# Will this change to a Trainium2 kernel pass its check?

The kernel runs 3 model parts in a row (gptneo, yuan, nllbd) on the 8 cores of one Trainium2 chip. It is written with Tile and Bass and kept as a source tree under src/, which a build step joins into one file. The check builds it, runs it in the instruction-level simulator with the race detector on, and compares the outputs with a reference. The source before the change passes.

## The change

~~~diff
--- a/src/common/bias.py
+++ b/src/common/bias.py
@@ -1,4 +1,5 @@
 def make(k):
+    k.pool.wait_ge(k.sem["qkv_pe"], 3)
     k.pool.tensor_copy(
         k.at["pick"][:, :, :], k.at["ident"][0:8, 0:8].unsqueeze(2).broadcast_to([8, 8, 128])
     ).then_inc(k.sem["pick"], 1)
--- a/src/gptneo/finish.py
+++ b/src/gptneo/finish.py
@@ -10,28 +10,27 @@
     for r in range(8):
         mm = k.pe.matmul(acc, at["perm"][:, :], at["parts"][:, r, :], start=False, stop=r == 7)
     mm.then_inc(sem["sum_pe"], 1)
-    k.act.wait_ge(sem["sum_pe"], 1)
-    k.act.activation(at["y0"][:, :], acc, ACT.Copy).then_inc(sem["sum_act"], 1)
-    k.act.wait_ge(sem["sum_act"], 1)
+    k.dve.wait_ge(sem["sum_pe"], 1)
+    k.dve.tensor_copy(at["y0"][:, :], acc).then_inc(sem["sum_dve"], 1)
+    k.act.wait_ge(sem["sum_dve"], 1)
     k.act.activation(
         at["y0sq"][:, :], at["y0"][:, :], ACT.Square, accum_out=at["msg0"][:, 128:129]
     ).then_inc(sem["sum_act"], 1)
-    k.pe.wait_ge(sem["sum_act"], 1)
+    k.pe.wait_ge(sem["sum_dve"], 1)
     for i in range(2):
         k.pe.transpose(
             k.bank16(5)[:, i * 128 : i * 128 + 128], at["y0"][:, i::2], at["ident"][:, :]
         ).then_inc(sem["sum_pe"], 1)
     k.dve.wait_ge(sem["small"], 16 * SMALL)
     k.dve.tensor_copy(at["g_next32"][:, :], at["g_next"][:, :]).then_inc(sem["sum_dve"], 1)
-    k.dve.wait_ge(sem["sum_dve"], 1)
+    k.dve.wait_ge(sem["sum_dve"], 2)
     k.dve.wait_ge(sem["sum_pe"], 3)
     for i in range(2):
         k.dve.tensor_scalar(
             at["msg0"][:, i * 64 : i * 64 + 64].bitcast(BF16), k.bank16(5)[:, i * 128 : i * 128 + 128],
             at["g_next32"][:, i : i + 1], None, op0=OP.mult,
         ).then_inc(sem["sum_dve"], 1)
-    k.pool.wait_ge(sem["sum_act"], 2)
-    k.pool.wait_ge(sem["sum_dve"], 3)
+    k.pool.wait_ge(sem["sum_act"], 1)
+    k.pool.wait_ge(sem["sum_dve"], 4)
     exchange.gather(k, at["msgs0"][:, :, :], at["msg0"][:, :], "got_y0t")
-    exchange.gather(k, at["y0_all"][:, :, :], at["y0"][:, :], "got_y0")
 
--- a/src/nllbd/load.py
+++ b/src/nllbd/load.py
@@ -17,11 +17,12 @@
     return out + [(k.at[n][:, :, :], tiles(k, n), None) for n in ("w_ck", "w_cv")]
 def loads(k):
     out = [(k.at["w_att"][:, i, :, :], tiles(k, n), ("sc_pe", 2)) for i, n in enumerate(("w_q", "w_k", "w_v", "w_cq"))]
+    quiet = ("got_y1", 16)
     for i, n in enumerate(("w_o", "w_co")):
         src = k.ins[f"nllbd_{n}"][:, :].rearrange("(t p) n -> p t n", p=128)
-        out += [(k.at["w_out"][:, i, t, :], src[:, t, :], None) for t in range(8)]
+        out += [(k.at["w_out"][:, i, t, :], src[:, t, :], quiet) for t in range(8)]
     up = tiles(k, "w_up")
-    out += [(k.at["w_up3"][:, t : t + 2, :], up[:, t : t + 2, :], None) for t in (0, 2, 4, 6)]
+    out += [(k.at["w_up3"][:, t : t + 2, :], up[:, t : t + 2, :], ("got_mix3", 16)) for t in (0, 2, 4, 6)]
     down = k.ins["nllbd_w_down"][:, :].rearrange("(t p) n -> p t n", p=128)
     return out + [(k.at["w_down3"][:, t, :], down[:, t, :], None) for t in range(4)]
 
--- a/src/nllbd/memory.py
+++ b/src/nllbd/memory.py
@@ -8,14 +8,15 @@
         k.pe.wait_ge(sem[f"ring{i % RING}"], LOAD * (i // RING + 1))
     k.pe.wait_ge(sem["small3"], 16 * SMALL)
     k.pe.wait_ge(sem["pick"], 1)
-    k.pe.wait_ge(sem["kt_act"], 16)
-    k.pe.wait_ge(sem["kt_dve"], 16)
+    k.pe.wait_ge(sem["soft_act0"], 2)
+    k.pe.wait_ge(sem["soft_act1"], 2)
+    k.pe.wait_ge(sem["soft_dve0"], 8)
     for a in range(3):
         if a == 2:
             k.pe.wait_ge(sem["mem_act"], 1)
-        pe.transposes(k, 6 + a % 2, [at["mem"][:, a, t::8] for t in range(8)]).then_inc(sem["mem_pe"], 1)
+        pe.transposes(k, a % 2, [at["mem"][:, a, t::8] for t in range(8)]).then_inc(sem["mem_pe"], 1)
         out = at["memt"][:, :, a * 128 : a * 128 + 128]
-        tile = k.bank16(6 + a % 2).rearrange("p (t n) -> p t n", t=8)
+        tile = k.bank16(a % 2).rearrange("p (t n) -> p t n", t=8)
         if a % 2:
             k.dve.wait_ge(sem["mem_pe"], a + 1)
             k.dve.tensor_copy(out, tile).then_inc(sem["mem_dve"], 1)
@@ -25,7 +26,7 @@
     k.pe.wait_ge(sem["mem_act"], 2)
     k.pe.wait_ge(sem["mem_dve"], 1)
     everything = slice(0, 128)
-    keys = k.bank[5][:, 0:384]
+    keys = k.bank[4][:, 0:384]
     pe.chain(k, keys, [(at["w_ck"][:, t, :], at["memt"][:, t, :]) for t in range(8)], stop=False, skip_group_check=True)
     for a in range(3):
         row = bias.along_partitions(k, at["own3"], 4, everything)
@@ -34,12 +35,12 @@
     for a in range(3):
         pairs = [(at["memt"][:, t, a * 128 : a * 128 + 128], at["w_cv"][:, t, :]) for t in range(8)]
         pairs.append(bias.along_columns(k, at["own3"], 5, everything))
-        mm = pe.chain(k, k.bank[7][:, a * 128 : a * 128 + 128], pairs)
+        mm = pe.chain(k, k.bank[5][:, a * 128 : a * 128 + 128], pairs)
     mm.then_inc(sem["mem_pe"], 1)
     k.act.wait_ge(sem["mem_pe"], 4)
     k.act.activation(at["kct"][:, :], keys, ACT.Copy).then_inc(sem["mem_act"], 1)
     k.dve.wait_ge(sem["mem_pe"], 5)
-    k.dve.tensor_copy(at["vc"][:, :], k.bank[7][:, 0:384]).then_inc(sem["mem_dve"], 1)
+    k.dve.tensor_copy(at["vc"][:, :], k.bank[5][:, 0:384]).then_inc(sem["mem_dve"], 1)
     k.dve.wait_ge(sem["small3"], 16 * SMALL)
     k.dve.tensor_copy(at["gb3f"][:, :, :], at["gb3"][:, :, :]).then_inc(sem["mem_dve"], 1)
 
--- a/src/schedule.py
+++ b/src/schedule.py
@@ -17,30 +17,32 @@
 def gptneo_layer(k):
     stream.batch(k, "rows", load.rows(k), k.act)
     stream.batch(k, "small", load.small(k), k.act)
-    stream.batch(k, "cos", yuan_load.small(k), k.act)
-    stream.batch(k, "small3", nllbd_load.small(k), k.act)
     loads = load.loads(k) + yuan_load.projections(k) + yuan_load.keys(k) + nllbd_load.memory(k)
     stream.feed(k, 0, loads + yuan_load.values(k) + nllbd_load.loads(k))
     consts.make(k)
     norm.emit(k)
+    stream.batch(k, "cos", yuan_load.small(k), k.pool)
+    stream.batch(k, "small3", nllbd_load.small(k), k.pool)
     consts.later(k)
     up.emit(k)
     down.emit(k)
-    keys.emit(k, 0, 8)
     finish.emit(k)
 def yuan_layer(k):
-    keys.emit(k, 8, 16)
     project.emit(k)
     rotate.emit(k)
-    keys.emit(k, 16, 32)
-    k.pool.wait_ge(k.sem["qkv_pe"], 3)
     bias.make(k)
     consts.causal(k, nllbd.NEG)
-    scores.emit(k, 0)
-    scores.emit(k, 1)
+    stream.batch(k, "w_o", yuan_load.w_o(k), k.pool)
+    exchange.gather(k, k.at["y0_all"][:, :, :], k.at["y0"][:, :], "got_y0")
+    for n in range(34):
+        if n < 32:
+            keys.emit(k, n)
+        if n >= 2:
+            scores.emit(k, n - 2)
+        if n == 20:
+            soft.emit(k, 0)
+    soft.emit(k, 1)
     memory.emit(k)
-    soft.emit(k, 0)
-    soft.emit(k, 1)
     for h in range(2):
         values.emit(k, h)
     output.emit(k)
--- a/src/yuan/keys.py
+++ b/src/yuan/keys.py
@@ -1,19 +1,18 @@
 from src.common import pe
 from src.common.names import ACT, LOAD, RING
-from src.yuan import config, load
-def emit(k, first, last):
-    at, sem = k.at, k.sem
-    for n in range(first, last):
-        i = config.KEY_LOADS + n
-        k.pe.wait_ge(sem[f"ring{i % RING}"], LOAD * (i // RING + 1))
-        k.pe.wait_ge(sem["kt_dve" if n % 2 else "kt_act"], n // 2)
-        tiles = [at["kv"][:, n, r * 128 : r * 128 + 128] for r in range(8)]
-        pe.transposes(k, 6 + n % 2, tiles).then_inc(sem["kt_pe"], 1)
-        if n % 2:
-            k.dve.wait_ge(sem["kt_pe"], n + 1)
-            k.dve.tensor_copy(at["kt"][:, n, :], k.bank16(7)).then_inc(sem["kt_dve"], 1)
-        else:
-            k.act.wait_ge(sem["kt_pe"], n + 1)
-            k.act.activation(at["kt"][:, n, :], k.bank16(6), ACT.Copy).then_inc(sem["kt_act"], 1)
-            load.w_o(k, n // 2)
+from src.yuan import config
+def emit(k, n):
+    at, sem, i = k.at, k.sem, config.KEY_LOADS + n
+    k.pe.wait_ge(sem[f"ring{i % RING}"], LOAD * (i // RING + 1))
+    k.pe.wait_ge(sem["kt_dve" if n % 2 else "kt_act"], n // 2)
+    tiles = [at["kv"][:, n, r * 128 : r * 128 + 128] for r in range(8)]
+    pe.transposes(k, 6 + n % 2, tiles).then_inc(sem["kt_pe"], 1)
+    out = at["kt"][:, n, :].rearrange("p (f r c) -> p f r c", f=8, r=8)
+    tile = k.bank16(6 + n % 2).rearrange("p (r c f) -> p f r c", f=8, r=8)
+    if n % 2:
+        k.dve.wait_ge(sem["kt_pe"], n + 1)
+        k.dve.tensor_copy(out, tile).then_inc(sem["kt_dve"], 1)
+    else:
+        k.act.wait_ge(sem["kt_pe"], n + 1)
+        k.act.activation(out, tile, ACT.Copy).then_inc(sem["kt_act"], 1)
 
--- a/src/yuan/load.py
+++ b/src/yuan/load.py
@@ -19,6 +19,7 @@
         (k.at["cos"][:, 64:128], k.ins["yuan_cos"][0:1, :].partition_broadcast(128)),
         (k.at["sin"][:, :], k.ins["yuan_sin"][0:1, :].partition_broadcast(128)),
     ]
-def w_o(k, t):
-    k.act.dma_start(k.at["w_o"][:, t, :], k.ins["yuan_w_o"][t * 128 : t * 128 + 128, :]).then_inc(k.sem["w_o"], 16)
+def w_o(k):
+    src = k.ins["yuan_w_o"][:, :].rearrange("(t p) n -> p t n", p=128)
+    return [(k.at["w_o"][:, t : t + 4, :], src[:, t : t + 4, :]) for t in (0, 4, 8, 12)]
 
--- a/src/yuan/output.py
+++ b/src/yuan/output.py
@@ -4,7 +4,7 @@
     at, sem = k.at, k.sem
     k.pool.wait_ge(sem["mix_act"], 2)
     exchange.gather(k, at["mixes"][:, :, :], at["mixt"][:, :], "got_mix")
-    k.pe.wait_ge(sem["w_o"], 16 * 16)
+    k.pe.wait_ge(sem["w_o"], 16 * 4)
     k.pe.wait_ge(sem["qkv_act"], 1)
     acc = k.bank[4][:, 0:256]
     k.pe.matmul(acc, at["unperm"][:, :], at["y0"][:, :], start=True, stop=False)
--- a/src/yuan/scores.py
+++ b/src/yuan/scores.py
@@ -1,16 +1,17 @@
 from src.yuan import rotate
-def emit(k, h):
-    at, sem = k.at, k.sem
-    k.pe.wait_ge(sem["rot_dve"], rotate.SPREAD)
-    k.pe.wait_ge(sem["kt_act"], 8 * h + 8)
-    k.pe.wait_ge(sem["kt_dve"], 8 * h + 8)
-    for m in range(32):
-        block = at["kt"][:, 16 * h + m // 2, :].rearrange("p (r c) -> p r c", r=8)
+def emit(k, n):
+    at, sem, h, g = k.at, k.sem, n // 16, n % 16
+    if n == 0:
+        k.pe.wait_ge(sem["rot_dve"], rotate.SPREAD)
+    k.pe.wait_ge(sem["kt_dve" if n % 2 else "kt_act"], n // 2 + 1)
+    for m in (2 * g, 2 * g + 1):
         for j in range(4):
+            f = 2 * j + m % 2
             mm = k.pe.matmul(
-                k.bank[h][32 * j : 32 * j + 32, 0:128].rearrange("p (r c) -> p r c", r=8),
-                at["spread"][:, 4 * h + j, m * 32 : m * 32 + 32], block[:, :, 2 * j + m % 2 :: 8],
+                k.bank[h][32 * j : 32 * j + 32, 0:128],
+                at["spread"][:, 4 * h + j, m * 32 : m * 32 + 32], at["kt"][:, n, f * 128 : f * 128 + 128],
                 start=m == 0, stop=m == 31, tile_position=(0, 32 * j),
             )
-    mm.then_inc(sem["sc_pe"], 1)
+    if g == 15:
+        mm.then_inc(sem["sc_pe"], 1)
 
~~~

## Review

The change itself moves banks, semaphore counts, DMA queues and engine order. In what order does src/schedule.py emit the stages, and on which engines do its batches run?

~~~text
$ cat -n src/schedule.py | sed -n '1,80p'
1	from src.common import bias, consts, exchange, stream
2	from src.gptneo import down, finish, load, norm, up
3	from src.nllbd import attend, memory, merge, mlp, project as nllbd_project
4	from src.nllbd import config as nllbd
5	from src.nllbd import finish as nllbd_finish
6	from src.nllbd import load as nllbd_load
7	from src.nllbd import norm as nllbd_norm
8	from src.yuan import keys, output, project, rotate, scores, soft, values
9	from src.yuan import load as yuan_load
10	def store(k):
11	    flat = [k.at[f"y{i}_all"][:, :, :].rearrange("p a c -> p (a c)") for i in range(3)]
12	    rows = k.outs[0][:, :].rearrange("(g j i) c -> j g i c", j=4, i=2)
13	    for j in range(4):
14	        k.act.dma_start(rows[j, :, :, :], flat[0][32 * j : 32 * j + 32, :])
15	    k.sp.dma_start(k.outs[2][:, :], flat[2])
16	    k.sp.dma_start(k.outs[1][:, :], flat[1])
17	def gptneo_layer(k):
18	    stream.batch(k, "rows", load.rows(k), k.act)
19	    stream.batch(k, "small", load.small(k), k.act)
20	    stream.batch(k, "cos", yuan_load.small(k), k.act)
21	    stream.batch(k, "small3", nllbd_load.small(k), k.act)
22	    loads = load.loads(k) + yuan_load.projections(k) + yuan_load.keys(k) + nllbd_load.memory(k)
23	    stream.feed(k, 0, loads + yuan_load.values(k) + nllbd_load.loads(k))
24	    consts.make(k)
25	    norm.emit(k)
26	    consts.later(k)
27	    up.emit(k)
28	    down.emit(k)
29	    keys.emit(k, 0, 8)
30	    finish.emit(k)
31	def yuan_layer(k):
32	    keys.emit(k, 8, 16)
33	    project.emit(k)
34	    rotate.emit(k)
35	    keys.emit(k, 16, 32)
36	    k.pool.wait_ge(k.sem["qkv_pe"], 3)
37	    bias.make(k)
38	    consts.causal(k, nllbd.NEG)
39	    scores.emit(k, 0)
40	    scores.emit(k, 1)
41	    memory.emit(k)
42	    soft.emit(k, 0)
43	    soft.emit(k, 1)
44	    for h in range(2):
45	        values.emit(k, h)
46	    output.emit(k)
47	def nllbd_layer(k):
48	    at, sem = k.at, k.sem
49	    x = at["y1_all"][:, 0:4, :].rearrange("p a c -> p (a c)")
50	    k.dve.wait_ge(sem["got_y1"], exchange.ALL)
51	    k.pe.wait_ge(sem["got_y1"], exchange.ALL)
52	    k.pe.wait_ge(sem["causal"], 2)
53	    nllbd_norm.emit(k, 0, x)
54	    nllbd_project.own(k)
55	    k.pe.wait_ge(sem["proj_act"], 1)
56	    k.pe.wait_ge(sem["proj_dve"], 1)
57	    attend.emit(k, 0, at["qkt"][:, 0:128], at["qkt"][:, 128:256], [at["v3"]], at["mixt3"][:, :], at["mixes3"][:, :, :], "got_mix3")
58	    merge.emit(k, 0, at["mixes3"], "got_mix3", x, at["x2"])
59	    nllbd_norm.emit(k, 1, at["x2"])
60	    nllbd_project.cross(k)
61	    k.pe.wait_ge(sem["proj_act"], 2)
62	    vc = [at["vc"][:, j * 128 : j * 128 + 128] for j in range(3)]
63	    attend.emit(k, 1, at["qct"][:, :], at["kct"][:, :], vc, at["mixtc"][:, :], at["mixesc"][:, :, :], "got_mixc")
64	    merge.emit(k, 1, at["mixesc"], "got_mixc", at["x2"], at["x3"])
65	    nllbd_finish.own_columns(k)
66	    nllbd_norm.emit(k, 2, at["x3"])
67	    mlp.up(k)
68	    mlp.down(k)
69	    nllbd_finish.emit(k)
70	def run(k):
71	    with k.tc.tile_critical(name="layers"):
72	        gptneo_layer(k)
73	        yuan_layer(k)
74	        nllbd_layer(k)
75	        k.pool.wait_ge(k.sem["sent"], 9 * exchange.SENT)
76	        k.sp.wait_ge(k.sem["got_y0"], exchange.ALL)
77	        k.sp.wait_ge(k.sem["got_y1"], exchange.ALL)
78	        k.sp.wait_ge(k.sem["got_y2"], exchange.ALL)
79	        for name in ("y0_all", "y1_all", "y2_all"):
80	            k.sp.clobber_nop([k.sp.lower_ap(k.at[name][:, :, :])])
~~~

src/schedule.py lines 17-74 gave the stage order. How do batch and feed issue loads and honour the third element of a load?

~~~text
$ cat -n src/common/stream.py | sed -n '1,12p'
1	from src.common.names import LOAD, RING
2	AHEAD = 6
3	def feed(k, first, loads):
4	    for i, (dst, src, gate) in enumerate(loads, first):
5	        if gate:
6	            k.sp.wait_ge(k.sem[gate[0]], gate[1])
7	        if i >= AHEAD:
8	            k.sp.wait_ge(k.sem[f"ring{(i - AHEAD) % RING}"], LOAD * ((i - AHEAD) // RING + 1))
9	        k.sp.dma_start(dst, src).then_inc(k.sem[f"ring{i % RING}"], LOAD)
10	def batch(k, sem, loads, engine):
11	    for dst, src in loads:
12	        engine.dma_start(dst, src).then_inc(k.sem[sem], 16)
~~~

src/common/stream.py lines 2-9 showed feed waits its gate on SP and six loads back. By the diff, the nllbd loads of w_out and w_up3 gain guards on got_y1 and got_mix3. What does src/nllbd/load.py hold before the change, and where does each list of loads wait?

~~~text
$ cat -n src/nllbd/load.py | sed -n '1,26p'
1	from src.nllbd import config
2	def small(k):
3	    vec = lambda n: k.ins[f"nllbd_{n}"][:]
4	    out = []
5	    for u, n in enumerate(config.NORMS):
6	        out.append((k.at["gb3"][:, 2 * u, :], vec(f"g_{n}").rearrange("(p t) -> p t", t=8)))
7	        out.append((k.at["gb3"][:, 2 * u + 1, :], vec(f"b_{n}").rearrange("(p t) -> p t", t=8)))
8	    out += [(k.at["own3"][i : i + 1, :], vec(n).unsqueeze(0)) for i, n in enumerate(config.OWN)]
9	    out += [(k.at["wide3"][i : i + 1, :], vec(n).unsqueeze(0)) for i, n in enumerate(config.WIDE)]
10	    return out + [(k.at["up3"][:, :], vec("b_up").rearrange("(j n) -> j n", n=128))]
11	SMALL = 16
12	def tiles(k, n, t=8):
13	    return k.ins[f"nllbd_{n}"][:, :].rearrange("(p t) n -> p t n", t=t)
14	def memory(k):
15	    mem = k.ins["nllbd_mem"][:, :].rearrange("(p a) c -> p a c", a=3)
16	    out = [(k.at["mem"][:, a, :], mem[:, a, :], ("qkv_pe", 3)) for a in range(3)]
17	    return out + [(k.at[n][:, :, :], tiles(k, n), None) for n in ("w_ck", "w_cv")]
18	def loads(k):
19	    out = [(k.at["w_att"][:, i, :, :], tiles(k, n), ("sc_pe", 2)) for i, n in enumerate(("w_q", "w_k", "w_v", "w_cq"))]
20	    for i, n in enumerate(("w_o", "w_co")):
21	        src = k.ins[f"nllbd_{n}"][:, :].rearrange("(t p) n -> p t n", p=128)
22	        out += [(k.at["w_out"][:, i, t, :], src[:, t, :], None) for t in range(8)]
23	    up = tiles(k, "w_up")
24	    out += [(k.at["w_up3"][:, t : t + 2, :], up[:, t : t + 2, :], None) for t in (0, 2, 4, 6)]
25	    down = k.ins["nllbd_w_down"][:, :].rearrange("(t p) n -> p t n", p=128)
26	    return out + [(k.at["w_down3"][:, t, :], down[:, t, :], None) for t in range(4)]
~~~

The schedule interleaves keys.emit, scores.emit and soft.emit. What does src/yuan/soft.py do per half, on which engines, banks and semaphores?

~~~text
$ cat -n src/yuan/soft.py | sed -n '1,43p'
1	from src.common import softmax
2	from src.common.names import ACT, OP
3	from src.yuan import config, rotate
4	def emit(k, h):
5	    at, sem, d, a = k.at, k.sem, k.sem[f"soft_dve{h}"], k.sem[f"soft_act{h}"]
6	    new, shift, tot = at["s_new"][:, h : h + 1], at["shift"][:, h : h + 1], at["tot"][:, h : h + 1]
7	    p8, scale = at[f"p{h}"], config.SCALE
8	    scores = k.bank[h][:, 0:128]
9	    k.dve.wait_ge(sem["sc_pe"], h + 1)
10	    k.dve.wait_ge(sem["rot_dve"], rotate.SCORE)
11	    k.dve.reduce_max(shift, scores, axis=k.x_axis).then_inc(d, 1)
12	    k.dve.wait_ge(d, 1)
13	    k.dve.tensor_scalar(shift, shift, new, -scale, op0=OP.max, op1=OP.mult).then_inc(d, 1)
14	    k.act.wait_ge(d, 2)
15	    softmax.exp(k, p8[:, :, :], scores.unsqueeze(2).broadcast_to([128, 128, 8]), shift, scale, at["sum"][:, h : h + 1], a)
16	    k.act.activation(at["p_new"][:, h : h + 1], new, ACT.Exp, bias=shift, scale=scale).then_inc(a, 1)
17	    k.dve.wait_ge(a, 2)
18	    k.dve.tensor_scalar(
19	        tot, at["sum"][:, h : h + 1], 0.125, at["p_new"][:, h : h + 1], op0=OP.mult, op1=OP.add
20	    ).then_inc(d, 1)
21	    k.dve.wait_ge(d, 3)
22	    k.dve.reciprocal(tot, tot).then_inc(d, 1)
23	    k.dve.wait_ge(d, 4)
24	    k.dve.tensor_scalar(at[f"inv{h}"][:, :], at["ident"][:, :], tot, None, op0=OP.mult).then_inc(d, 1)
25	    k.dve.tensor_scalar(
26	        at[f"diag{h}"][:, :], at["unperm"][:, :], at["p_new"][:, h : h + 1], tot,
27	        op0=OP.mult, op1=OP.mult,
28	    ).then_inc(d, 1)
29	    k.pe.wait_ge(d, 5)
30	    for r in range(8):
31	        mm = k.pe.matmul(
32	            k.bank[4 + 2 * h + r // 4][:, r % 4 * 128 : r % 4 * 128 + 128],
33	            p8[:, r * 16 : r * 16 + 16, :].rearrange("p a b -> p (a b)"), at[f"inv{h}"][:, :],
34	        )
35	        if r % 4 == 3:
36	            mm.then_inc(sem["pt_pe"], 1)
37	    k.dve.wait_ge(sem["mask"], 2)
38	    for half in range(2):
39	        k.dve.wait_ge(sem["pt_pe"], 2 * h + half + 1)
40	        k.dve.tensor_tensor(
41	            at[f"pd{h}"][:, 4 * half : 4 * half + 4, :], k.bank[4 + 2 * h + half][:, :].rearrange("p (r c) -> p r c", r=4),
42	            at["mask"][:, :].unsqueeze(1).broadcast_to([128, 4, 128]), OP.mult,
43	        ).then_inc(d, 1)
~~~

soft.py lines 30-35 write banks 4 to 7. Which banks do the memory stage's neighbours in values use, and what waits guard them?

~~~text
$ cat -n src/yuan/values.py | sed -n '1,25p'
1	from src.common.names import ACT, LOAD, RING
2	from src.yuan import config
3	def emit(k, h):
4	    at, sem = k.at, k.sem
5	    bank = k.bank[2 + h]
6	    k.pe.wait_ge(sem["qkv_act"], 1)
7	    k.pe.wait_ge(sem[f"soft_dve{h}"], 6)
8	    k.pe.matmul(
9	        bank[:, 0:128], at["v16"][:, h * 128 : h * 128 + 128], at[f"diag{h}"][:, :], start=True, stop=False,
10	        skip_group_check=True,
11	    )
12	    k.pe.wait_ge(sem[f"soft_dve{h}"], 8)
13	    for g in range(16):
14	        i = config.VALUE_LOADS + 16 * h + g
15	        k.pe.wait_ge(sem[f"ring{i % RING}"], LOAD * (i // RING + 1))
16	        for r in range(8):
17	            weights = at[f"pd{h}"][:, r, :].rearrange("p (j g i) -> p j g i", j=4, i=2)
18	            mm = k.pe.matmul(
19	                bank[:, 8 * g : 8 * g + 8].rearrange("p (j i) -> p j i", i=2),
20	                at["kv"][:, 16 * h + g, r * 128 : r * 128 + 128], weights[:, :, g, :],
21	                start=False, stop=g == 15 and r == 7, skip_group_check=True,
22	            )
23	    mm.then_inc(sem["pv_pe"], 1)
24	    k.act.wait_ge(sem["pv_pe"], h + 1)
25	    k.act.activation(at["mixt"][:, h * 128 : h * 128 + 128], bank[:, 0:128], ACT.Copy).then_inc(sem["mix_act"], 1)
~~~

soft.py lines 4-43 gave, per half, eight increments of soft_dve and two of soft_act, which are waited for. What does the memory stage do in full, with which banks and counts?

~~~text
$ cat -n src/nllbd/memory.py | sed -n '1,44p'
1	from src.common import bias, pe
2	from src.common.names import ACT, LOAD, RING
3	from src.nllbd import config
4	from src.nllbd.load import SMALL
5	def emit(k):
6	    at, sem = k.at, k.sem
7	    for i in range(config.MEM_LOADS, config.MEM_LOADS + 5):
8	        k.pe.wait_ge(sem[f"ring{i % RING}"], LOAD * (i // RING + 1))
9	    k.pe.wait_ge(sem["small3"], 16 * SMALL)
10	    k.pe.wait_ge(sem["pick"], 1)
11	    k.pe.wait_ge(sem["kt_act"], 16)
12	    k.pe.wait_ge(sem["kt_dve"], 16)
13	    for a in range(3):
14	        if a == 2:
15	            k.pe.wait_ge(sem["mem_act"], 1)
16	        pe.transposes(k, 6 + a % 2, [at["mem"][:, a, t::8] for t in range(8)]).then_inc(sem["mem_pe"], 1)
17	        out = at["memt"][:, :, a * 128 : a * 128 + 128]
18	        tile = k.bank16(6 + a % 2).rearrange("p (t n) -> p t n", t=8)
19	        if a % 2:
20	            k.dve.wait_ge(sem["mem_pe"], a + 1)
21	            k.dve.tensor_copy(out, tile).then_inc(sem["mem_dve"], 1)
22	        else:
23	            k.act.wait_ge(sem["mem_pe"], a + 1)
24	            k.act.activation(out, tile, ACT.Copy).then_inc(sem["mem_act"], 1)
25	    k.pe.wait_ge(sem["mem_act"], 2)
26	    k.pe.wait_ge(sem["mem_dve"], 1)
27	    everything = slice(0, 128)
28	    keys = k.bank[5][:, 0:384]
29	    pe.chain(k, keys, [(at["w_ck"][:, t, :], at["memt"][:, t, :]) for t in range(8)], stop=False, skip_group_check=True)
30	    for a in range(3):
31	        row = bias.along_partitions(k, at["own3"], 4, everything)
32	        mm = pe.chain(k, keys[:, a * 128 : a * 128 + 128], [row], start=False, stop=a == 2, skip_group_check=True)
33	    mm.then_inc(sem["mem_pe"], 1)
34	    for a in range(3):
35	        pairs = [(at["memt"][:, t, a * 128 : a * 128 + 128], at["w_cv"][:, t, :]) for t in range(8)]
36	        pairs.append(bias.along_columns(k, at["own3"], 5, everything))
37	        mm = pe.chain(k, k.bank[7][:, a * 128 : a * 128 + 128], pairs)
38	    mm.then_inc(sem["mem_pe"], 1)
39	    k.act.wait_ge(sem["mem_pe"], 4)
40	    k.act.activation(at["kct"][:, :], keys, ACT.Copy).then_inc(sem["mem_act"], 1)
41	    k.dve.wait_ge(sem["mem_pe"], 5)
42	    k.dve.tensor_copy(at["vc"][:, :], k.bank[7][:, 0:384]).then_inc(sem["mem_dve"], 1)
43	    k.dve.wait_ge(sem["small3"], 16 * SMALL)
44	    k.dve.tensor_copy(at["gb3f"][:, :, :], at["gb3"][:, :, :]).then_inc(sem["mem_dve"], 1)
~~~

Banks 4 to 7 are reused by several stages. Which banks does src/yuan/project.py write and read, and what does it wait on from finish?

~~~text
$ cat -n src/yuan/project.py | sed -n '1,27p'
1	from src.common import exchange
2	from src.common.names import ACT, BF16, LOAD, OP, RING
3	from src.yuan import config
4	def emit(k):
5	    at, sem = k.at, k.sem
6	    k.dve.wait_ge(sem["got_y0t"], exchange.ALL)
7	    k.dve.tensor_reduce(at["ms"][:, :], at["msgs0"][:, :, 128], axis=k.x_axis, op=OP.add).then_inc(sem["rms"], 1)
8	    k.dve.wait_ge(sem["rms"], 1)
9	    k.dve.tensor_scalar(
10	        at["ms"][:, :], at["ms"][:, :], 1.0 / config.WIDTH, config.EPS, op0=OP.mult, op1=OP.add
11	    ).then_inc(sem["rms"], 1)
12	    k.pool.wait_ge(sem["rms"], 2)
13	    k.pool.tensor_tensor(at["rs"][:, :], at["ms"][:, :], at["mhalf"][:, :], OP.pow).then_inc(sem["rms"], 1)
14	    k.pe.wait_ge(sem["got_y0t"], exchange.ALL)
15	    for t in range(16):
16	        xt = at["msgs0"][:, t // 2, t % 2 * 64 : t % 2 * 64 + 64].bitcast(BF16)
17	        for c in range(3):
18	            i = config.W_LOADS + 4 * c + t // 4
19	            if t % 4 == 0:
20	                k.pe.wait_ge(sem[f"ring{i % RING}"], LOAD * (i // RING + 1))
21	            w = at["w_qkv"][:, c, t // 2, t % 2 * 256 : t % 2 * 256 + 256]
22	            mm = k.pe.matmul(k.bank[3 + c][:, 0:256], xt, w, start=t == 0, stop=t == 15)
23	            if t == 15:
24	                mm.then_inc(sem["qkv_pe"], 1)
25	    k.act.wait_ge(sem["rms"], 3)
26	    k.act.wait_ge(sem["qkv_pe"], 3)
27	    k.act.activation(at["v16"][:, :], k.bank[5][:, 0:256], ACT.Copy, scale=at["rs"][:, :]).then_inc(sem["qkv_act"], 1)
~~~

The output stage waits w_o at a new count and writes bank 4. What does src/yuan/output.py wait on before bank 4 is overwritten, and where is got_y1 sent?

~~~text
$ cat -n src/yuan/output.py | sed -n '1,20p'
1	from src.common import exchange
2	from src.common.names import ACT
3	def emit(k):
4	    at, sem = k.at, k.sem
5	    k.pool.wait_ge(sem["mix_act"], 2)
6	    exchange.gather(k, at["mixes"][:, :, :], at["mixt"][:, :], "got_mix")
7	    k.pe.wait_ge(sem["w_o"], 16 * 16)
8	    k.pe.wait_ge(sem["qkv_act"], 1)
9	    acc = k.bank[4][:, 0:256]
10	    k.pe.matmul(acc, at["unperm"][:, :], at["y0"][:, :], start=True, stop=False)
11	    k.pe.wait_ge(sem["got_mix"], exchange.ALL)
12	    for t in range(16):
13	        mm = k.pe.matmul(
14	            acc, at["mixes"][:, t // 2, t % 2 * 128 : t % 2 * 128 + 128], at["w_o"][:, t, :], start=False, stop=t == 15
15	        )
16	    mm.then_inc(sem["o_pe"], 1)
17	    k.act.wait_ge(sem["o_pe"], 1)
18	    k.act.activation(at["y1"][:, :], acc, ACT.Copy).then_inc(sem["o_act"], 1)
19	    k.pool.wait_ge(sem["o_act"], 1)
20	    exchange.gather(k, at["y1_all"][:, :, :], at["y1"][:, :], "got_y1")
~~~

Bank 4's new reader in memory.py line 40 is on ACT, and output.py line 10 overwrites it on PE. Which lines in src/ raise or wait on mem_act, mem_dve, mem_pe or mix_act?

~~~text
$ grep -rnE 'mem_act|mem_dve|mem_pe|mix_act|qkv_act|o_act|pv_pe' src
src/nllbd/norm.py:15:    k.act.wait_ge(sem["mem_dve"], 3)
src/nllbd/norm.py:17:    k.dve.wait_ge(sem["mem_dve"], 3)
src/nllbd/memory.py:15:            k.pe.wait_ge(sem["mem_act"], 1)
src/nllbd/memory.py:16:        pe.transposes(k, 6 + a % 2, [at["mem"][:, a, t::8] for t in range(8)]).then_inc(sem["mem_pe"], 1)
src/nllbd/memory.py:20:            k.dve.wait_ge(sem["mem_pe"], a + 1)
src/nllbd/memory.py:21:            k.dve.tensor_copy(out, tile).then_inc(sem["mem_dve"], 1)
src/nllbd/memory.py:23:            k.act.wait_ge(sem["mem_pe"], a + 1)
src/nllbd/memory.py:24:            k.act.activation(out, tile, ACT.Copy).then_inc(sem["mem_act"], 1)
src/nllbd/memory.py:25:    k.pe.wait_ge(sem["mem_act"], 2)
src/nllbd/memory.py:26:    k.pe.wait_ge(sem["mem_dve"], 1)
src/nllbd/memory.py:33:    mm.then_inc(sem["mem_pe"], 1)
src/nllbd/memory.py:38:    mm.then_inc(sem["mem_pe"], 1)
src/nllbd/memory.py:39:    k.act.wait_ge(sem["mem_pe"], 4)
src/nllbd/memory.py:40:    k.act.activation(at["kct"][:, :], keys, ACT.Copy).then_inc(sem["mem_act"], 1)
src/nllbd/memory.py:41:    k.dve.wait_ge(sem["mem_pe"], 5)
src/nllbd/memory.py:42:    k.dve.tensor_copy(at["vc"][:, :], k.bank[7][:, 0:384]).then_inc(sem["mem_dve"], 1)
src/nllbd/memory.py:44:    k.dve.tensor_copy(at["gb3f"][:, :, :], at["gb3"][:, :, :]).then_inc(sem["mem_dve"], 1)
src/common/names.py:11:    "kt_pe", "kt_act", "kt_dve", "rms", "qkv_pe", "qkv_act", "rot_dve", "qt_pe", "spread",
src/common/names.py:12:    "sc_pe", "pt_pe", "soft_dve0", "soft_act0", "soft_dve1", "soft_act1", "pv_pe", "mix_act", "w_o", "o_pe", "o_act",
src/common/names.py:14:    "small3", "pick", "causal", "mem_pe", "mem_act", "mem_dve", "ln", "ln_pe", "ln_act", "ln_dve", "proj_pe", "proj_act", "proj_dve",
src/yuan/output.py:5:    k.pool.wait_ge(sem["mix_act"], 2)
src/yuan/output.py:8:    k.pe.wait_ge(sem["qkv_act"], 1)
src/yuan/output.py:18:    k.act.activation(at["y1"][:, :], acc, ACT.Copy).then_inc(sem["o_act"], 1)
src/yuan/output.py:19:    k.pool.wait_ge(sem["o_act"], 1)
src/yuan/values.py:6:    k.pe.wait_ge(sem["qkv_act"], 1)
src/yuan/values.py:23:    mm.then_inc(sem["pv_pe"], 1)
src/yuan/values.py:24:    k.act.wait_ge(sem["pv_pe"], h + 1)
src/yuan/values.py:25:    k.act.activation(at["mixt"][:, h * 128 : h * 128 + 128], bank[:, 0:128], ACT.Copy).then_inc(sem["mix_act"], 1)
src/yuan/project.py:27:    k.act.activation(at["v16"][:, :], k.bank[5][:, 0:256], ACT.Copy, scale=at["rs"][:, :]).then_inc(sem["qkv_act"], 1)
~~~

The grep in src/ shows no wait on mem_act's third increment, which memory.py line 40 raises on ACT; by the diff that line now reads bank 4, and output.py line 10, listed above, rewrites bank 4 on PE. The finish change renumbers sum_act and sum_dve. What does the whole of src/gptneo/finish.py wait on before and after y0?

~~~text
$ cat -n src/gptneo/finish.py | sed -n '1,36p'
1	from src.common import exchange
2	from src.common.names import ACT, BF16, OP
3	from src.gptneo.load import SMALL
4	def emit(k):
5	    at, sem = k.at, k.sem
6	    acc = k.bank[4][:, 0:256]
7	    k.pe.matmul(acc, at["perm"][:, :], at["x_own"][:, :], start=True, stop=False)
8	    k.pe.matmul(acc, at["ones"][:, :], at["b_down"][:, :], start=False, stop=False)
9	    k.pe.wait_ge(sem["got_parts"], exchange.ALL)
10	    for r in range(8):
11	        mm = k.pe.matmul(acc, at["perm"][:, :], at["parts"][:, r, :], start=False, stop=r == 7)
12	    mm.then_inc(sem["sum_pe"], 1)
13	    k.act.wait_ge(sem["sum_pe"], 1)
14	    k.act.activation(at["y0"][:, :], acc, ACT.Copy).then_inc(sem["sum_act"], 1)
15	    k.act.wait_ge(sem["sum_act"], 1)
16	    k.act.activation(
17	        at["y0sq"][:, :], at["y0"][:, :], ACT.Square, accum_out=at["msg0"][:, 128:129]
18	    ).then_inc(sem["sum_act"], 1)
19	    k.pe.wait_ge(sem["sum_act"], 1)
20	    for i in range(2):
21	        k.pe.transpose(
22	            k.bank16(5)[:, i * 128 : i * 128 + 128], at["y0"][:, i::2], at["ident"][:, :]
23	        ).then_inc(sem["sum_pe"], 1)
24	    k.dve.wait_ge(sem["small"], 16 * SMALL)
25	    k.dve.tensor_copy(at["g_next32"][:, :], at["g_next"][:, :]).then_inc(sem["sum_dve"], 1)
26	    k.dve.wait_ge(sem["sum_dve"], 1)
27	    k.dve.wait_ge(sem["sum_pe"], 3)
28	    for i in range(2):
29	        k.dve.tensor_scalar(
30	            at["msg0"][:, i * 64 : i * 64 + 64].bitcast(BF16), k.bank16(5)[:, i * 128 : i * 128 + 128],
31	            at["g_next32"][:, i : i + 1], None, op0=OP.mult,
32	        ).then_inc(sem["sum_dve"], 1)
33	    k.pool.wait_ge(sem["sum_act"], 2)
34	    k.pool.wait_ge(sem["sum_dve"], 3)
35	    exchange.gather(k, at["msgs0"][:, :, :], at["msg0"][:, :], "got_y0t")
36	    exchange.gather(k, at["y0_all"][:, :, :], at["y0"][:, :], "got_y0")
~~~

memory.py uses softmax.exp's increments as its release of banks 0 and 1. Does src/common/softmax.py raise the given semaphore once on ACT?

~~~text
$ cat -n src/common/softmax.py | sed -n '1,3p'
1	from src.common.names import ACT
2	def exp(k, out, scores, shift, scale, total, sem):
3	    k.act.activation(out, scores, ACT.Exp, bias=shift, scale=scale, accum_out=total).then_inc(sem, 1)
~~~

soft.py line 15 calls softmax.exp, and memory.py chains through pe. Does src/common/pe.py put any wait on PE that could order kct's read before output?

~~~text
$ cat -n src/common/pe.py | sed -n '1,8p'
1	def chain(k, out, pairs, start=True, stop=True, **how):
2	    for n, (lhst, rhs) in enumerate(pairs):
3	        mm = k.pe.matmul(out, lhst, rhs, start=start and n == 0, stop=stop and n == len(pairs) - 1, **how)
4	    return mm
5	def transposes(k, bank, tiles, first=0):
6	    for n, tile in enumerate(tiles, first):
7	        mm = k.pe.transpose(k.bank16(bank)[:, n * 128 : n * 128 + 128], tile, k.at["ident"][:, :])
8	    return mm
~~~

pe.py and softmax.py hold no PE wait. Does the check report bank 4 between kct's copy and output's first matmul?

## Verdict

1. The change moves the memory stage behind soft.emit(1) and puts its keys in bank 4 and its values in bank 5. It also interleaves keys with scores, gates w_out and w_up3, moves loads to pool and renumbers finish.
2. Bank 4, before: its last reader ahead of output was soft(0) on DVE (soft.py 40-43), and values.py 12 made PE wait for soft_dve0 at 8.
3. Bank 4, now: ACT reads it into kct (memory.py 40) and raises mem_act to 3. PE waits for mem_act at most at 2 (memory.py 25). values waits for qkv_act, soft_dve and rings, and output.py 7-10 waits for w_o and qkv_act, then starts a matmul in bank 4. DVE reaches soft_dve1 at 8 before its memory work. got_mix, which follows kct on ACT, is awaited one line too late (output.py 11). The read and the overwrite are unordered: this fires.
4. Closed: banks 0 and 1 by soft_act at 2; soft(0)'s bank 5 by v16 preceding exp on ACT; soft(1)'s banks 6 and 7 by the kt waits of scores; finish's counts by DVE order (y0, g_next32, msg0); kt order by f*128 + r*16 + c.
5. Gates: w_att is issued before the got_y1 gate, w_out before got_mix3, so no cycle appears.

Forecast: data race.

## The check

~~~text
tile_stack_gptneo_yuan_nllbd.py: 36 modules, 1001 lines
E   concourse.bass_interp.WorkerRaceCondition: Worker process crashed during simulation: 1 (exit code 1), 2 (exit code 1), 3 (exit code 1), 4 (exit code 1), 5 (exit code 1), 6 (exit code 1), 7 (exit code 1), 8 (exit code 1)
E   Worker 1 raised bass_rust.PsumBankConflict: PSUM bank conflict (core 0): PE WRITE(bank4) and the earlier Activation READ(bank4) both use PSUM bank 4, partitions 0-31, and nothing orders them: the earlier instruction is Activation instruction #43 and engine PE is only synchronized with Activation instructions through #42. Two engines may not access one 2048-byte PSUM bank within the same 32-partition quadrant at the same time, reads included and whether or not their bytes overlap (here partitions 0-127 on Activation and 0-127 on PE): the bank is one single-ported RAM per partition and the hardware does not arbitrate. On trn2 the NEFF runs to completion and NRT reports TRAINIUM_NC_ERROR_TYPE_PSUM_COLLISION (NRT_EXEC_COMPLETED_WITH_ERR, code 1004), a colliding read can return corrupted data and a colliding Activation or DVE write is mostly dropped; measured for every pairing of a PE write, an Activation read or write and a DVE read or write in one block, clean across quadrants and across banks. Order the two with a semaphore wait, or put them on different banks. (neuron-cc's schedul
E   Prior Instruction I-1866 : ACT Activation wait:S[mem_pe]>=4 out=[dt.bfloat16@timed_kernel/kct_110_set:[[384, 128], [1, 384]]] in=[dt.float32@bank4_set:[[512, 128], [1, 384]], 0, 1, 0] func=ActivationFunctionType.Copy  update:S[mem_act]++1 layer=timed_kernel
E   Current Instruction I-2175 :  PE Matmult wait:S[qkv_act]>=1 out=[dt.float32@bank4_set:[[512, 128], [1, 256]]] in=[dt.bfloat16@timed_kernel/y0_168_set:[[256, 128], [1, 256]], dt.bfloat16@timed_kernel/unperm_156_set:[[128, 128], [1, 128]]] start_tensor_calc=True stop_tensor_calc=False tile_size=(128, 128) tile_position=(0, 0)  layer=timed_kernel
E   Prior READ AP: PhysicalAccessPattern(ap=[[512, 128], [1, 384]], offset=0, dtype=dt.float32, dynamic_ap_info=None, memref='bank4', memsetref='bank4_set', shape_register=None, bass_ap=None)
E   Current WRITE AP: PhysicalAccessPattern(ap=[[512, 128], [1, 256]], offset=0, dtype=dt.float32, dynamic_ap_info=None, memref='bank4', memsetref='bank4_set', shape_register=None, bass_ap=None)
E   Prior Instruction Traceback:
E     File "test_sim_stack_gptneo_yuan_nllbd.py", line 1161, in test_tile_stack_gptneo_yuan_nllbd
E       _rtest()
E     File "test_sim_stack_gptneo_yuan_nllbd.py", line 867, in test_tile_stack_gptneo_yuan_nllbd
E       _ret = tile_stack_gptneo_yuan_nllbd_kernel(tc, ins, outs)
E     File "src/main.py:13, in tile_stack_gptneo_yuan_nllbd_kernel
E       schedule__run(k)
E     File "src/schedule.py:75, in schedule__run
E       schedule__yuan_layer(k)
E     File "src/schedule.py:45, in schedule__yuan_layer
E       nllbd_memory__emit(k)
E     File "src/nllbd/memory.py:41, in nllbd_memory__emit
E       k.act.activation(at["kct"][:, :], keys, common_names__ACT.Copy).then_inc(sem["mem_act"], 1)
E   Current Instruction Traceback:
E     File "test_sim_stack_gptneo_yuan_nllbd.py", line 1161, in test_tile_stack_gptneo_yuan_nllbd
E       _rtest()
E     File "test_sim_stack_gptneo_yuan_nllbd.py", line 867, in test_tile_stack_gptneo_yuan_nllbd
E       _ret = tile_stack_gptneo_yuan_nllbd_kernel(tc, ins, outs)
E     File "src/main.py:13, in tile_stack_gptneo_yuan_nllbd_kernel
E       schedule__run(k)
E     File "src/schedule.py:75, in schedule__run
E       schedule__yuan_layer(k)
E     File "src/schedule.py:48, in schedule__yuan_layer
E       yuan_output__emit(k)
E     File "src/yuan/output.py:10, in yuan_output__emit
E       k.pe.matmul(acc, at["unperm"][:, :], at["y0"][:, :], start=True, stop=False)
E   (The other workers' errors are in this exception's `raised`, and on stderr.)
1 failed
~~~

## Finding the cause

Yes: the check reported bank 4, with ACT's kct copy as the prior read and PE's first matmul of output as the write. PE knows Activation through #42 and the copy is #43, so the third increment of mem_act is unseen by PE. Does a wait for that increment in src/yuan/output.py order the pair and let the kernel pass?

The message names a PE write to bank 4 at src/yuan/output.py line 10 against the earlier Activation read of bank 4 into kct, in src/nllbd/memory.py. Before the change, kct's keys were formed in bank 5. The change sets keys = k.bank[4][:, 0:384] and emits memory after soft.emit(1). ACT then waits for mem_pe at 4, reads bank 4 and raises mem_act to 3, but PE waits for mem_act no further than 2. PE goes through values and on to output, waits for w_o at 64 and qkv_act at 1, and starts the unperm matmul in bank 4. The got_mix wait stands after that matmul, so nothing orders it behind the read. The new bank in memory.py, together with memory's new place in the stage order, likely set it off.

~~~diff
--- a/src/yuan/output.py
+++ b/src/yuan/output.py
@@ -6,6 +6,7 @@
     exchange.gather(k, at["mixes"][:, :, :], at["mixt"][:, :], "got_mix")
     k.pe.wait_ge(sem["w_o"], 16 * 4)
     k.pe.wait_ge(sem["qkv_act"], 1)
+    k.pe.wait_ge(sem["mem_act"], 3)
     acc = k.bank[4][:, 0:256]
     k.pe.matmul(acc, at["unperm"][:, :], at["y0"][:, :], start=True, stop=False)
     k.pe.wait_ge(sem["got_mix"], exchange.ALL)
~~~

The bank 4 conflict should go away, since ACT copies kct ahead of the mixt copies and PE issues the keys matmuls ahead of this wait, so no cycle arises. The kernel likely passes; the remaining doubt lies with pool's DMAs beside the remote gathers.

~~~text
tile_stack_gptneo_yuan_nllbd.py: 36 modules, 1002 lines
Relative error of output 0 in the simulator: 2.730e-03
Relative error of output 1 in the simulator: 4.034e-03
Relative error of output 2 in the simulator: 6.542e-03
1 passed
~~~

## Why

The change forms the keys of src/nllbd/memory.py in bank 4 instead of bank 5 and emits memory after both soft stages. ACT copies bank 4 into kct and raises mem_act to 3, while PE waits for mem_act at 2 at most. In src/yuan/output.py the unperm matmul writes bank 4 before the got_mix wait, and no PE wait ahead of it covers that copy; the check reported PsumBankConflict on these two instructions. With one added PE wait for mem_act at 3 before the matmul, the changed kernel passed; the runs do not separate the new bank from the new stage order. Before the change and in the version that passed, a PE wait ahead of output's first matmul covered the last read of bank 4 before it (soft_dve0 at 8, mem_act at 3); in the failing version none did.

Read before the verdict: src/schedule.py:1-80, src/common/stream.py:1-12, src/nllbd/load.py:1-26, src/yuan/soft.py:1-43, src/yuan/values.py:1-25, src/nllbd/memory.py:1-44, src/yuan/project.py:1-27, src/yuan/output.py:1-20, src/gptneo/finish.py:1-36, src/common/softmax.py:1-3, src/common/pe.py:1-8.
